# Will this change to a Trainium2 kernel pass its check?

The kernel runs 3 model parts in a row (pythia1b, helium, granmoe) on the 8 cores of one Trainium2 chip. It is written with Tile and Bass and kept as a source tree under src/, which a build step joins into one file. The check builds it, runs it in the instruction-level simulator with the race detector on, and compares the outputs with a reference. The source before the change passes.

## The change

~~~diff
--- a/src/common/setup.py
+++ b/src/common/setup.py
@@ -1,5 +1,5 @@
 from src.common import constants
-from src.common.names import BF, F32, P
+from src.common.names import ACT, BF, F32, P
 from src.common.vectors import FIRST, SECOND, Vectors
 def place(k):
     place = k.arena.place
@@ -11,6 +11,7 @@
     k.vectors = [Vectors(k, 1024, FIRST, "a"), Vectors(k, 2304, SECOND, "b")]
 def early(k):
     nc = k.nc
+    nc.scalar.preload_act_table(ACT.Sqrt)
     constants.identity(nc, k.ident[:])
     nc.vector.memset(k.eps[:, 0:1], 1e-6)
     nc.vector.memset(k.eps[:, 1:2], 1e-5)
--- a/src/pythia1b/load.py
+++ b/src/pythia1b/load.py
@@ -4,15 +4,13 @@
 def rows(k, s):
     p, x = k.py, k.ins["pythia1b_x"]
     for i in range(3):
-        for h, queue in enumerate((k.nc.scalar, k.nc.sync)):
-            cols = slice(1024 * h, 1024 * h + 1024)
-            k.stream.load(s, p.x[i], p.x[i][:, cols], x[i * P:(i + 1) * P, cols], queue)
+        k.stream.load(s, p.x[i], p.x[i][:], x[i * P:(i + 1) * P, :], k.nc.scalar)
 def angles(k):
     names = zip(k.py.angles, ("pythia1b_cos", "pythia1b_sin"))
     return [(t, t[:, :, 32 * h:32 * h + 32], k.ins[name][:, :].rearrange("(t p) n -> p t n", p=P)) for t, name in names for h in range(2)]
 def residual(k):
-    src = k.ins["pythia1b_x"][:, bass.ds(k.nc.sync.partition_id() * 256, 256)]
-    k.nc.sync.dma_start(out=k.py.xc[:], in_=src.rearrange("(t p) n -> p t n", p=P))
+    src = k.ins["pythia1b_x"][:, bass.ds(k.nc.scalar.partition_id() * 256, 256)]
+    k.nc.scalar.dma_start(out=k.py.xc[:], in_=src.rearrange("(t p) n -> p t n", p=P))
 def weights(k):
     p = k.py
     w = lambda n: k.ins["pythia1b_" + n]
--- a/src/pythia1b/norm.py
+++ b/src/pythia1b/norm.py
@@ -27,28 +27,29 @@
     evacuate.copy(k, reader, bank, done, p.xt[:, 8 * h:8 * h + 8, i * P:(i + 1) * P], bank.b.rearrange("p (c t) -> p c t", c=8))
     s.frees(bank.free, p.xt)
     s.frees(done, p.x[i])
+def scale_on_dve(k, i, h, m):
+    nc, p = k.nc, k.py
+    half = p.x[i][:, 1024 * h:1024 * h + 1024]
+    return k.dve.up(nc.vector.tensor_scalar(out=half, in0=half, scalar1=p.mv[:, i, 0:1], scalar2=p.mv[:, i, 3:4], op0=ALU.subtract, op1=ALU.mult), after=m)
 def emit(k):
     nc, p = k.nc, k.py
     act, dve = nc.scalar, nc.vector
+    scaled = []
     with Section(k) as s:
         for c in range(4):
             chunk(k, 0, c)
-        roots = [root(k, 0)]
-        scaled = []
+        m = root(k, 0)
         for i in (1, 2):
-            for c in range(4):
+            chunk(k, i, 0)
+            scaled.append(scale_on_act(k, i - 1, factors(k, i - 1, m)))
+            for c in range(1, 4):
                 chunk(k, i, c)
-                if c == 1:
-                    scaled.append(scale_on_act(k, i - 1, factors(k, i - 1, roots[-1])))
-            roots.append(root(k, i))
-            turn(k, s, i - 1, 0, scaled[i - 1], act)
-            if i == 2:
-                m = factors(k, 2, roots[2])
-                halves = [k.dve.up(dve.tensor_scalar(out=p.x[2][:, 1024 * h:1024 * h + 1024], in0=p.x[2][:, 1024 * h:1024 * h + 1024],
-                                                     scalar1=p.mv[:, 2, 0:1], scalar2=p.mv[:, 2, 3:4], op0=ALU.subtract, op1=ALU.mult), after=m) for h in range(2)]
-            turn(k, s, i - 1, 1, scaled[i - 1], (act, dve)[i - 1])
-        turn(k, s, 2, 0, halves[0], dve)
-        turn(k, s, 2, 1, halves[1], act)
+            m = root(k, i)
+        m = factors(k, 2, m)
+        halves = [scale_on_dve(k, 2, h, m) for h in range(2)]
+        for i, marks, readers in ((0, scaled[:1] * 2, (act, act)), (1, scaled[1:] * 2, (dve, dve)), (2, halves, (dve, act))):
+            for h in range(2):
+                turn(k, s, i, h, marks[h], readers[h])
         s.frees(halves[1], p.stats, p.mv)
         s.frees(scaled[1], p.mv)
 
--- a/src/pythia1b/plan.py
+++ b/src/pythia1b/plan.py
@@ -17,7 +17,7 @@
         self.mv = a("att", 5664, "mv", [P, 3, 5], F32, (1, 1))
         self.soft = a("const", 1536, "soft", [Q, 4, 4], F32, (3, 4))
         self.bias = a("const", 1600, "bias_od", [P, 2], F32, (0, 10))
-        self.xc = a("att", 0, "xc", [P, 3, 256], BF, (0, 3))
+        self.xc = a("att", 0, "xc", [P, 3, 256], BF, (2, 6))
         self.angles = [a("att", 1536 + 384 * i, f"angles{i}", [P, 3, 64], BF, (0, 1)) for i in range(2)]
         self.xct = a("att", 2304, "xct", [P, 2, ROWS], BF, (0, 10))
         self.cos = a("att", 3840, "cos", [64, ROWS], BF, (0, 2))
@@ -28,7 +28,7 @@
         self.turn = a("att", 9984, "turn", [64, 2, ROWS], F32, (2, 2))
         self.p = [a("att", 9984 + 768 * i, f"p{i}", [Q, ROWS], BF, (3, 4)) for i in range(4)]
         self.pt = [a("att", 3840, "pt_early", [P, 2, HALF], BF, (4, 4)), a("att", 13056, "pt_late", [P, 3, HALF], BF, (4, 4))]
-        self.mix = [a("att", 0, "mix_early", [P, 2, HALF], BF, (4, 9)), a("att", 4608, "mix_late", [P, 2, HALF], BF, (4, 5))]
+        self.mix = [a("att", 1536, "mix_early", [P, 2, HALF], BF, (4, 9)), a("att", 4608, "mix_late", [P, 2, HALF], BF, (4, 5))]
         self.hid = [[a("hid", 3072 * (1 - h) + 384 * f, f"hid{h}{f}", [P, HALF], BF, (4, 5) if h else (6, 9)) for f in range(FF_TILES)] for h in range(2)]
         self.part = [[a("part", 3072 * j, f"part{h}{j}", [P, 8, HALF], BF, (5, 6) if h else (9, 10)) for j in range(2)] for h in range(2)]
         self.recv = [None, [a("late", 3072 * j, f"recv1{j}", [P, 8, HALF], BF, (0, 6)) for j in range(2)]]
--- a/src/pythia1b/project.py
+++ b/src/pythia1b/project.py
@@ -1,10 +1,12 @@
 from src.common import evacuate, matmul
-from src.common.names import ALU, P
+from src.common.names import ACT, ALU, P
 from src.common.order import Section, wait
 from src.pythia1b import rotary, tables
 from src.pythia1b.config import K, ROWS, SCALE
-def affine(k, out, gain, bias, c):
+def affine(k, out, gain, bias, c, engine=None):
     nc, p = k.nc, k.py
+    if engine is nc.scalar:
+        return k.act.up(engine.activation(out=out[:, c, :], in_=p.xt[:, c, :], func=ACT.Identity, bias=k.col(bias, c), scale=k.col(gain, c)))
     return k.dve.up(nc.vector.tensor_scalar(out=out[:, c, :], in0=p.xt[:, c, :], scalar1=k.col(gain, c), scalar2=k.col(bias, c), op0=ALU.mult, op1=ALU.add))
 def side(k, s, name, m, marks=None):
     nc, p = k.nc, k.py
@@ -30,8 +32,10 @@
 def emit(k):
     p = k.py
     with Section(k) as s:
-        wait(k.nc.vector, k.vectors[0].turn(s))
-        ready = [affine(k, p.ha, "pythia1b_g_a", "pythia1b_b_a", c) for c in range(K)]
+        there = k.vectors[0].turn(s)
+        wait(k.nc.vector, there)
+        wait(k.nc.scalar, there)
+        ready = [affine(k, p.ha, "pythia1b_g_a", "pythia1b_b_a", c, k.nc.scalar if c % 3 == 2 else k.nc.vector) for c in range(K)]
         there = k.vectors[1].turn(s)
         wait(k.nc.vector, there)
         wait(k.nc.scalar, there)
@@ -48,6 +52,7 @@
         values(k, s, 1)
         done, there = values(k, s, 2)
         s.frees(hm, p.xt, p.hm)
+        s.frees(ready[14], p.xt)
         s.frees(done, p.ha, p.w_v)
         s.frees(done_k, p.w_k)
         s.frees(done_q, p.w_q)
--- a/src/schedule.py
+++ b/src/schedule.py
@@ -31,21 +31,19 @@
     with Section(k) as s:
         load.rows(k, s)
         k.stream.batch(s, k.small[0], k.vectors[0].loads(), k.nc.scalar)
-        k.stream.run(s, weights[:2])
         k.stream.batch(s, k.small[1], k.vectors[1].loads() + load.angles(k) + granmoe_load.angles(k), k.nc.sync)
-        k.stream.run(s, weights[2:])
+        k.stream.run(s, weights)
         k.stream.run(s, granmoe_load.projections(k))
-    load.residual(k)
     setup.early(k)
     norm.emit(k)
     rotation.emit(k)
     project.emit(k)
+    load.residual(k)
 def attention_and_late_rows(k):
     p = k.py
     with Section(k) as s:
         k.stream.run(s, helium_load.gate_up(k))
         scores.emit(k, s)
-        tables.residual(k, s)
         up.tiles(k, s, LATE, (0, 1))
         mix.turn(k, s, LATE)
         up.tiles(k, s, LATE, (2,))
@@ -65,6 +63,7 @@
 def late_exchange(k):
     p = k.py
     with Section(k) as s:
+        tables.residual(k, s)
         up.tiles(k, s, EARLY, (0, 1, 2))
         fold.tile(k, s, LATE, 0)
     k.x.gather_tiles(p.y[0][:], p.own[LATE][0][:])
~~~

## Review

The change moves the residual load, tile xc's lifetime and mix_early's offset, and adds a mark that frees p.xt. What is the order of phases in schedule.py?

~~~text
$ cat -n src/schedule.py | sed -n '1,80p'
1	from src.common import rows, setup
2	from src.common.exchange import Exchange
3	from src.common.kernel import Kernel
4	from src.common.order import Section
5	from src.granmoe import keys, load as granmoe_load, mix as granmoe_mix, norm as granmoe_norm, output, project as granmoe_project
6	from src.granmoe import rotation, scores as granmoe_scores
7	from src.granmoe.plan import Plan as GranmoePlan
8	from src.helium import down as helium_down, fold as helium_fold, gate, load as helium_load, norm as helium_norm
9	from src.helium.plan import Plan as HeliumPlan
10	from src.pythia1b import down, fold, load, mix, norm, project, scores, tables, up
11	from src.pythia1b.config import EARLY, LATE
12	from src.pythia1b.plan import Plan as PythiaPlan
13	EVEN, ODD = range(0, 16, 2), range(1, 16, 2)
14	def run(tc, ins, outs):
15	    k = Kernel(tc, ins, outs)
16	    setup.place(k)
17	    k.py, k.he, k.gr = PythiaPlan(k), HeliumPlan(k), GranmoePlan(k)
18	    targets = [*k.py.recv[LATE], *k.py.recv[EARLY], *k.py.y, k.he.recv, k.he.last_recv, k.gr.recv, *k.py.dram, k.he.dram]
19	    with tc.manual_schedule():
20	        k.x = Exchange(k, [t[:] if len(t.shape) < 3 or t not in (*k.py.dram, k.he.dram) else t[:, :, :] for t in targets], 14)
21	        first_rows(k)
22	        attention_and_late_rows(k)
23	        late_exchange(k)
24	        helium(k)
25	        granmoe(k)
26	        ends(k)
27	        k.x.close()
28	    k.arena.close()
29	def first_rows(k):
30	    weights = load.weights(k)
31	    with Section(k) as s:
32	        load.rows(k, s)
33	        k.stream.batch(s, k.small[0], k.vectors[0].loads(), k.nc.scalar)
34	        k.stream.run(s, weights[:2])
35	        k.stream.batch(s, k.small[1], k.vectors[1].loads() + load.angles(k) + granmoe_load.angles(k), k.nc.sync)
36	        k.stream.run(s, weights[2:])
37	        k.stream.run(s, granmoe_load.projections(k))
38	    load.residual(k)
39	    setup.early(k)
40	    norm.emit(k)
41	    rotation.emit(k)
42	    project.emit(k)
43	def attention_and_late_rows(k):
44	    p = k.py
45	    with Section(k) as s:
46	        k.stream.run(s, helium_load.gate_up(k))
47	        scores.emit(k, s)
48	        tables.residual(k, s)
49	        up.tiles(k, s, LATE, (0, 1))
50	        mix.turn(k, s, LATE)
51	        up.tiles(k, s, LATE, (2,))
52	        mix.values(k, s, LATE)
53	        up.tiles(k, s, LATE, (3,))
54	        mix.turn(k, s, EARLY)
55	        up.tiles(k, s, LATE, (4,))
56	        mix.values(k, s, EARLY)
57	        up.tiles(k, s, LATE, (5, 6, 7))
58	        s.frees(k.mark["scores"], p.q, p.k)
59	    for j, which in enumerate((EVEN, ODD)):
60	        with Section(k) as s:
61	            if j == 0:
62	                k.stream.run(s, granmoe_load.cache(k, "v"))
63	            down.tiles(k, s, LATE, which)
64	        k.x.scatter_parts(p.recv[LATE][j][:], p.part[LATE][j][:])
65	def late_exchange(k):
66	    p = k.py
67	    with Section(k) as s:
68	        up.tiles(k, s, EARLY, (0, 1, 2))
69	        fold.tile(k, s, LATE, 0)
70	    k.x.gather_tiles(p.y[0][:], p.own[LATE][0][:])
71	    with Section(k) as s:
72	        fold.tile(k, s, LATE, 1)
73	    k.x.gather_tiles(p.y[1][:], p.own[LATE][1][:])
74	    with Section(k) as s:
75	        up.tiles(k, s, EARLY, (3, 4, 5, 6, 7))
76	    with Section(k) as s:
77	        k.stream.run(s, helium_load.down(k))
78	        k.stream.run(s, granmoe_load.cache(k, "k"))
79	        k.stream.run(s, granmoe_load.output(k))
80	def helium(k):
~~~

The schedule shows load.residual before setup.early and tables.residual in attention_and_late_rows; the change moves the latter into late_exchange. This read asks how order.py hands out marks, waits and frees, and what a Section does when it begins and ends.

~~~text
$ cat -n src/common/order.py | sed -n '1,70p'
1	class Count:
2	    def __init__(self, tc, name):
3	        self.name, self.sem = name, tc.alloc_semaphore(name)
4	        self.n = 0
5	        self.entry = 0
6	        self.seen = {}
7	    def up(self, inst, after=None, by=1):
8	        if after is not None and after[1] > after[0].entry:
9	            inst.wait_op(after[0].sem, after[1] - after[0].entry, "sem-ge")
10	        inst.then_inc(self.sem, by)
11	        self.n += by
12	        return self, self.n
13	def wait(engine, *marks):
14	    for mark in marks:
15	        if mark is None:
16	            continue
17	        count, value = mark
18	        if value > count.entry and value > count.seen.get(engine, 0):
19	            engine.wait_ge(count.sem, value - count.entry)
20	            count.seen[engine] = value
21	class Section:
22	    def __init__(self, k):
23	        self.k, self.done, self.last, self.constants = k, {}, {}, {}
24	    def __enter__(self):
25	        for count in self.k.counts:
26	            count.entry = count.n
27	            count.seen = {}
28	        self.guard = self.k.tc.tile_critical(done=self.done)
29	        self.guard.__enter__()
30	        self.banks = {}
31	        self.k.section = self
32	        return self
33	    def frees(self, mark, *tensors):
34	        count, value = mark
35	        assert value > count.entry, "a mark from before this section"
36	        for t in tensors:
37	            before = self.last.get((t.name, count.name))
38	            self.last[t.name, count.name] = (count, max(value, before[1] if before else 0), t)
39	    def __exit__(self, *exc):
40	        if exc[0] is None:
41	            for bank in self.banks.values():
42	                if bank.free is not None and bank.free[1] > bank.free[0].entry:
43	                    self.frees(bank.free, bank.tensor)
44	            for count, value, t in self.last.values():
45	                self.done.setdefault((count.sem, value - count.entry), []).append(t[:])
46	            for count in self.k.counts:
47	                if count.n > count.entry:
48	                    self.done.setdefault((count.sem, count.n - count.entry), [])
49	            if self.done:
50	                self.done[next(iter(self.done))].extend(t[:] for t in self.constants.values())
51	            self.k.section = None
52	        return self.guard.__exit__(*exc)
~~~

The change moves load.residual to the scalar queue. This read asks what bank tables.py takes for the transposes of xc.

~~~text
$ cat -n src/pythia1b/tables.py | sed -n '1,40p'
1	from src.common import evacuate, transpose
2	from src.common.names import ALU, P
3	from src.pythia1b.config import ROWS
4	def angles(k, s):
5	    p = k.py
6	    for table, t in zip(p.angles, (p.cos, p.sin)):
7	        bank = k.banks.next(s)
8	        pairs = [(bank.b[0:64, i * P:(i + 1) * P], table[:, i, :]) for i in range(3)]
9	        done = transpose.into(k, bank, pairs, P)
10	        there = evacuate.copy(k, k.nc.vector, bank, done, t[:], bank.b[0:64, 0:ROWS])
11	        s.frees(done, table)
12	        s.frees(there, t)
13	    return there
14	def residual(k, s):
15	    nc, p = k.nc, k.py
16	    for j in range(2):
17	        bank = k.banks.next(s)
18	        pairs = [(bank.b[:, i * P:(i + 1) * P], p.xc[:, i, j * P:(j + 1) * P]) for i in range(3)]
19	        done = transpose.into(k, bank, pairs, P)
20	        there = evacuate.copy(k, nc.vector, bank, done, p.xct[:, j, :], bank.b[:, 0:ROWS])
21	        s.frees(done, p.xc)
22	        s.frees(there, p.xct)
23	        there = k.dve.up(nc.vector.tensor_tensor(out=p.bias[:, j:j + 1], in0=k.col("pythia1b_b_o", j), in1=k.col("pythia1b_b_down", j), op=ALU.add))
24	        s.frees(there, p.bias)
~~~

The change puts every third of the ha affines (c % 3 == 2) on the scalar engine. This read asks what project.py waits on and frees around ha, hm and xt.

~~~text
$ cat -n src/pythia1b/project.py | sed -n '1,60p'
1	from src.common import evacuate, matmul
2	from src.common.names import ALU, P
3	from src.common.order import Section, wait
4	from src.pythia1b import rotary, tables
5	from src.pythia1b.config import K, ROWS, SCALE
6	def affine(k, out, gain, bias, c):
7	    nc, p = k.nc, k.py
8	    return k.dve.up(nc.vector.tensor_scalar(out=out[:, c, :], in0=p.xt[:, c, :], scalar1=k.col(gain, c), scalar2=k.col(bias, c), op0=ALU.mult, op1=ALU.add))
9	def side(k, s, name, m, marks=None):
10	    nc, p = k.nc, k.py
11	    w, out = (p.w_k, p.k) if name == "k" else (p.w_q, p.q)
12	    bank = k.banks.next(s)
13	    wait(nc.tensor, bank.free)
14	    for c in range(K):
15	        wait(nc.tensor, marks and marks[c])
16	        inst = nc.tensor.matmul(bank.f[:, 0:ROWS], lhsT=w[:, c, m * P:(m + 1) * P], rhs=p.ha[:, c, :], start=c == 0, stop=c == K - 1)
17	    done = k.pe.up(inst)
18	    column = k.col("pythia1b_b_" + name, m)
19	    if name == "k":
20	        evacuate.add_column(k, nc.scalar, bank, done, out[:, m, :], bank.f[:, 0:ROWS], column)
21	    else:
22	        evacuate.add_then_scale(k, bank, done, out[:, m, :], bank.f[:, 0:ROWS], column, SCALE)
23	    return done, bank.free
24	def values(k, s, i):
25	    nc, p = k.nc, k.py
26	    bank = k.banks.next(s)
27	    pairs = [(p.ha[:, c, i * P:(i + 1) * P], p.w_v[:, c, :]) for c in range(K)]
28	    done = matmul.group(k, bank, bank.f[:, 0:256], pairs)
29	    return done, evacuate.copy(k, nc.scalar, bank, done, p.v[:, i, :], bank.f[:, 0:256])
30	def emit(k):
31	    p = k.py
32	    with Section(k) as s:
33	        wait(k.nc.vector, k.vectors[0].turn(s))
34	        ready = [affine(k, p.ha, "pythia1b_g_a", "pythia1b_b_a", c) for c in range(K)]
35	        there = k.vectors[1].turn(s)
36	        wait(k.nc.vector, there)
37	        wait(k.nc.scalar, there)
38	        for c in range(K):
39	            hm = affine(k, p.hm, "pythia1b_g_m", "pythia1b_b_m", c)
40	        _, k0 = side(k, s, "k", 0, ready)
41	        done_k, k1 = side(k, s, "k", 1)
42	        wait(k.nc.vector, tables.angles(k, s))
43	        _, q0 = side(k, s, "q", 0)
44	        turned_k = rotary.turn(k, s, p.k, k0)
45	        done_q, q1 = side(k, s, "q", 1)
46	        values(k, s, 0)
47	        turned_q = rotary.turn(k, s, p.q, q0)
48	        values(k, s, 1)
49	        done, there = values(k, s, 2)
50	        s.frees(hm, p.xt, p.hm)
51	        s.frees(done, p.ha, p.w_v)
52	        s.frees(done_k, p.w_k)
53	        s.frees(done_q, p.w_q)
54	        s.frees(k1, p.k)
55	        s.frees(turned_k, p.k)
56	        s.frees(turned_q, p.q, p.cos, p.sin, p.turn)
57	        s.frees(q1, p.q)
58	        s.frees(there, p.v)
59	        s.frees(done, k.swap)
~~~

tables.residual returns none of its marks; moved into late_exchange, it shares a section with fold.tile, which reads p.xct. Does fold.py wait on anything covering the writes of xct?

~~~text
$ cat -n src/pythia1b/fold.py | sed -n '1,40p'
1	from src.common import evacuate, fold
2	from src.pythia1b.config import HALF, columns
3	def tile(k, s, half, j):
4	    nc, p = k.nc, k.py
5	    bank = k.banks.next(s)
6	    recv, out = p.recv[half][j], p.own[half][j]
7	    done = fold.parts(k, bank, bank.f[:, 0:HALF], [recv[:, r, :] for r in range(8)] + [p.xct[:, j, columns(half)]])
8	    there = evacuate.add_column(k, nc.vector, bank, done, out[:], bank.f[:, 0:HALF], p.bias[:, j:j + 1])
9	    s.frees(done, recv, p.xct)
10	    s.frees(there, out, p.bias)
11	    return there
~~~

Whether xct is awaited depends on the common helpers. This grep asks where parts, into, copy, add_column, group, next, col and the bias tile are defined or used.

~~~text
$ grep -rnE 'def (parts|into|copy|add_column|add_then_scale|group|next|col|use|turn|loads|tiles|tile|columns|early)\b|p\.bias|\.bias\b|Count\(|counts|partition_id|preload_act' src
src/common/evacuate.py:3:def copy(k, engine, bank, ready, out, in_):
src/common/evacuate.py:10:def add_column(k, engine, bank, ready, out, in_, column):
src/common/evacuate.py:17:def add_then_scale(k, bank, ready, out, in_, column, factor):
src/common/transpose.py:2:def into(k, bank, pairs, rows, *marks):
src/common/banks.py:12:    def next(self, section):
src/common/stream.py:6:        self.lanes = [Count(k.tc, f"lane{i}") for i in range(LANES)]
src/common/order.py:25:        for count in self.k.counts:
src/common/order.py:46:            for count in self.k.counts:
src/common/setup.py:12:def early(k):
src/common/setup.py:24:def columns(k, name, n):
src/common/rows.py:4:def turn(k, s, own, rows, *marks):
src/common/vectors.py:17:    def loads(self):
src/common/vectors.py:20:    def turn(self, s):
src/common/fold.py:2:def parts(k, bank, out, parts_, *marks):
src/common/matmul.py:2:def group(k, bank, out, pairs, *marks):
src/common/kernel.py:11:        self.pe, self.act, self.dve, self.pool = (Count(tc, n) for n in ("pe", "act", "dve", "pool"))
src/common/kernel.py:13:        self.small = [Count(tc, f"small{i}") for i in range(2)]
src/common/kernel.py:14:        self.counts = [self.pe, self.act, self.dve, self.pool, *self.small, *self.stream.lanes]
src/common/kernel.py:17:    def col(self, name, i):
src/common/kernel.py:19:    def use(self, constant):
src/pythia1b/down.py:4:def tile(k, s, half, d):
src/pythia1b/down.py:15:def tiles(k, s, half, which):
src/pythia1b/mix.py:5:def turn(k, s, half):
src/pythia1b/norm.py:22:def turn(k, s, i, h, m, reader):
src/pythia1b/config.py:9:def columns(half):
src/pythia1b/tables.py:23:        there = k.dve.up(nc.vector.tensor_tensor(out=p.bias[:, j:j + 1], in0=k.col("pythia1b_b_o", j), in1=k.col("pythia1b_b_down", j), op=ALU.add))
src/pythia1b/tables.py:24:        s.frees(there, p.bias)
src/pythia1b/plan.py:19:        self.bias = a("const", 1600, "bias_od", [P, 2], F32, (0, 10))
src/pythia1b/fold.py:3:def tile(k, s, half, j):
src/pythia1b/fold.py:8:    there = evacuate.add_column(k, nc.vector, bank, done, out[:], bank.f[:, 0:HALF], p.bias[:, j:j + 1])
src/pythia1b/fold.py:10:    s.frees(there, out, p.bias)
src/pythia1b/up.py:5:def tile(k, s, half, f):
src/pythia1b/up.py:15:def tiles(k, s, half, which):
src/pythia1b/scores.py:4:def tile(k, s, i):
src/pythia1b/load.py:14:    src = k.ins["pythia1b_x"][:, bass.ds(k.nc.sync.partition_id() * 256, 256)]
src/pythia1b/rotary.py:5:def turn(k, s, t, there):
src/granmoe/mix.py:6:def turn(k, s, there):
src/granmoe/project.py:16:def turn(k, s, there):
src/granmoe/load.py:3:def tiles(ap):
src/helium/down.py:4:def tile(k, s, d):
(43 lines in all)
~~~

The up tiles stand between residual and fold in the changed section. This read asks which engine evacuates them.

~~~text
$ cat -n src/pythia1b/up.py | sed -n '1,40p'
1	from src.common.names import ACT, P
2	from src.common.order import wait
3	from src.common import matmul
4	from src.pythia1b.config import HALF, K, columns
5	def tile(k, s, half, f):
6	    nc, p = k.nc, k.py
7	    bank = k.banks.next(s)
8	    pairs = [(p.w_up[c // 4][:, c % 4, f * P:(f + 1) * P], p.hm[:, c, columns(half)]) for c in range(K)]
9	    done = matmul.group(k, bank, bank.f[:, 0:HALF], pairs)
10	    wait(nc.scalar, done)
11	    bank.free = k.act.up(nc.scalar.activation(out=p.hid[half][f][:], in_=bank.f[:, 0:HALF], func=ACT.Gelu_apprx_tanh, bias=k.col("pythia1b_b_up", f), scale=1.0))
12	    k.mark["hid", half, f] = bank.free
13	    s.frees(bank.free, p.hid[half][f])
14	    s.frees(done, p.hm, *p.w_up)
15	def tiles(k, s, half, which):
16	    for f in which:
17	        tile(k, s, half, f)
~~~

fold.tile passes no mark of its own to fold.parts, and up.tile evacuates on nc.scalar, so PE may read xct unwaited unless a bank's free mark covers it. How many banks cycle in banks.py?

~~~text
$ cat -n src/common/banks.py | sed -n '1,40p'
1	from src.common.names import BF, F32, P
2	class Bank:
3	    def __init__(self, nc, i):
4	        self.tensor = nc.alloc_psum_tensor(f"bank{i}", [P, 512], F32)
5	        self.f = self.tensor[:]
6	        self.b = self.tensor[:].bitcast(BF)
7	        self.free = None
8	class Banks:
9	    def __init__(self, nc):
10	        self.ring = [Bank(nc, i) for i in range(8)]
11	        self.turn = 0
12	    def next(self, section):
13	        bank = self.ring[self.turn % 8]
14	        self.turn += 1
15	        section.banks[bank.tensor.name] = bank
16	        return bank
17	    def plain(self):
18	        bank = self.ring[self.turn % 8]
19	        self.turn += 1
20	        return bank
~~~

fold.parts is the PE side of the read of xct. This read asks which marks src/common/fold.py waits on and in what order it takes its parts.

~~~text
$ cat -n src/common/fold.py | sed -n '1,30p'
1	from src.common import matmul
2	def parts(k, bank, out, parts_, *marks):
3	    return matmul.group(k, bank, out, [(k.use(k.ident)[:], part) for part in parts_], *marks)
~~~

up.tile calls matmul.group between the residual and the fold. This grep asks what src/common/matmul.py waits on, line by line.

~~~text
$ grep -rnE . src/common/matmul.py
1:from src.common.order import wait
2:def group(k, bank, out, pairs, *marks):
3:    nc = k.nc
4:    wait(nc.tensor, bank.free, *marks)
5:    last = len(pairs) - 1
6:    for i, (left, right) in enumerate(pairs):
7:        inst = nc.tensor.matmul(out, lhsT=left, rhs=right, start=i == 0, stop=i == last)
8:    return k.pe.up(inst)
~~~

The ring holds 8 banks; residual takes two, up (0, 1, 2) three, fold one, so no bank recurs, and entry marks are skipped. This grep asks where docs/ explain tile_critical, the same-engine order and the race detector.

~~~text
$ grep -rnE 'tile_critical|[Rr]ace|same engine|pipelin|in order' docs
(library or docs, not printed)
~~~

The docs grep pointed to docs/SKILL.md line 168, which names the Critical sections part of 02-tile.md. This grep asks which lines of that page speak of critical sections and their semaphores, and what they say.

~~~text
$ grep -rnE 'Critical sections|tile_critical' docs/trainium-docs/programming-models/02-tile.md
(library or docs, not printed)
~~~

Line 118 of 02-tile.md says that Tile puts in no waits between one instruction of a section's body and another, also where both run on the same engine. The open question is whether the PE read of xct in fold.tile without a wait is reported as a race.

## Verdict

1. The change moves the xc load behind project.emit onto the scalar queue, and tables.residual into the first late_exchange section, together with fold.tile(LATE, 0). It also splits the affines.
2. ACT affines: scalar waits for the vectors, PE for ready[c], and ready[14] frees xt.
3. xct: before, residual and fold lay in different sections, so Tile made fold wait for the listed value. Now both share one raw body, which gets no inner waits (02-tile.md). residual drops its marks; fold.parts gets none.
4. The section takes banks 2 + 3 + 1 = 6 of 8, so no bank.free of this section is awaited; up.tile evacuates on scalar. Thus no PE wait on dve separates the DVE copy to xct from the PE read.
5. Weightiest: steps 3 and 4, a data race on xct, even if the copy finishes earlier in time.

Forecast: data race.

## The check

~~~text
tile_stack_pythia1b_helium_granmoe.py: 48 modules, 1231 lines
E   concourse.bass_interp.WorkerRaceCondition: Worker process crashed during simulation: 2 (exit code 1), 3 (exit code 1), 4 (exit code 1), 5 (exit code 1), 6 (exit code 1), 7 (exit code 1), 8 (exit code 1)
E   Worker 2 raised bass_rust.RaceCondition: Single-core race (core 1)
E   READ(timed_kernel/xct_128) without proper synchronization with prior op WRITE(timed_kernel/xct_128) which is DVE instruction #100, but this READ is only synchronized with DVE instructions through #98.
E   Prior Instruction I-1230 : DVE TensorCopy wait:S[dve]>=91 out=[dt.bfloat16@timed_kernel/xct_128_set:[[768, 128], [1, 384]]] in=[dt.bfloat16@bank5_set:[[1024, 128], [1, 384]]]  update:S[dve]++1 layer=timed_kernel
E   Current Instruction I-1300 :  PE Matmult out=[dt.float32@bank2_set:[[512, 128], [1, 192]]] in=[dt.bfloat16@timed_kernel/xct_128_set+192:[[768, 128], [1, 192]], dt.bfloat16@timed_kernel/ident_94_set:[[128, 128], [1, 128]]] start_tensor_calc=False stop_tensor_calc=True tile_size=(128, 128) tile_position=(0, 0)  update:S[pe]++1 layer=timed_kernel
E   Prior WRITE AP: PhysicalAccessPattern(ap=[[768, 128], [1, 384]], offset=0, dtype=dt.bfloat16, dynamic_ap_info=None, memref='timed_kernel/xct_128', memsetref='timed_kernel/xct_128_set', shape_register=None, bass_ap=None)
E   Current READ AP: PhysicalAccessPattern(ap=[[768, 128], [1, 192]], offset=192, dtype=dt.bfloat16, dynamic_ap_info=None, memref='timed_kernel/xct_128', memsetref='timed_kernel/xct_128_set', shape_register=None, bass_ap=None)
E   Shadow view of prior WRITE:954
E   Shadow view of current READ:999
E   Prior Instruction Traceback:
E     File "test_sim_stack_pythia1b_helium_granmoe.py", line 1161, in test_tile_stack_pythia1b_helium_granmoe
E       _rtest()
E     File "test_sim_stack_pythia1b_helium_granmoe.py", line 867, in test_tile_stack_pythia1b_helium_granmoe
E       _ret = tile_stack_pythia1b_helium_granmoe_kernel(tc, ins, outs)
E     File "src/main.py:15, in tile_stack_pythia1b_helium_granmoe_kernel
E       schedule__run(tc, ins, outs)
E     File "src/schedule.py:23, in schedule__run
E       schedule__late_exchange(k)
E     File "src/schedule.py:66, in schedule__late_exchange
E       pythia1b_tables__residual(k, s)
E     File "src/pythia1b/tables.py:20, in pythia1b_tables__residual
E       there = common_evacuate__copy(k, nc.vector, bank, done, p.xct[:, j, :], bank.b[:, 0:pythia1b_config__ROWS])
E     File "src/common/evacuate.py:8, in common_evacuate__copy
E       bank.free = k.dve.up(engine.tensor_copy(out=out, in_=in_))
E   Current Instruction Traceback:
E     File "test_sim_stack_pythia1b_helium_granmoe.py", line 1161, in test_tile_stack_pythia1b_helium_granmoe
E       _rtest()
E     File "test_sim_stack_pythia1b_helium_granmoe.py", line 867, in test_tile_stack_pythia1b_helium_granmoe
E       _ret = tile_stack_pythia1b_helium_granmoe_kernel(tc, ins, outs)
E     File "src/main.py:15, in tile_stack_pythia1b_helium_granmoe_kernel
E       schedule__run(tc, ins, outs)
E     File "src/schedule.py:23, in schedule__run
E       schedule__late_exchange(k)
E     File "src/schedule.py:68, in schedule__late_exchange
E       pythia1b_fold__tile(k, s, pythia1b_config__LATE, 0)
E     File "src/pythia1b/fold.py:7, in pythia1b_fold__tile
E       done = common_fold__parts(k, bank, bank.f[:, 0:pythia1b_config__HALF], [recv[:, r, :] for r in range(8)] + [p.xct[:, j, pythia1b_config__columns(half)]])
E     File "src/common/fold.py:3, in common_fold__parts
E       return common_matmul__group(k, bank, out, [(k.use(k.ident)[:], part) for part in parts_], *marks)
E     File "src/common/matmul.py:7, in common_matmul__group
E       inst = nc.tensor.matmul(out, lhsT=left, rhs=right, start=i == 0, stop=i == last)
E   caused by RuntimeError: in instruction I-1300: OpDebugInfo(OpDebugInfoData { op_name: None, tensorizer_id: None, filename: Some("tile_stack_pythia1b_helium_granmoe.py"), lineno: Some(507), bass_funcname: Some("common_matmul__group"), kernel_name: Some("test_tile_stack_pythia1b_helium_granmoe:timed_kernel"), 
E   (The other workers' errors are in this exception's `raised`, and on stderr.)
1 failed
~~~

## Finding the cause

The run answered the open question: PE I-1300 reads xct without being ordered behind DVE #100, the copy in tables.residual. This look asks which errors of other workers check.log holds, and whether any names a different tile.

~~~text
$ grep -rnE 'raised|READ\(|WRITE\(|Warning|warning|Error' check.log
17:RuntimeError: in instruction I-1300: OpDebugInfo(OpDebugInfoData { op_name: None, tensorizer_id: None, filename: Some("tile_stack_pythia1b_helium_granmoe.py"), lineno: Some(507), bass_funcname: Some("common_matmul__group"), kernel_name: Some("test_tile_stack_pythia1b_helium_granmoe
83:RuntimeError: in instruction I-1300: OpDebugInfo(OpDebugInfoData { op_name: None, tensorizer_id: None, filename: Some("tile_stack_pythia1b_helium_granmoe.py"), lineno: Some(507), bass_funcname: Some("common_matmul__group"), kernel_name: Some("test_tile_stack_pythia1b_helium_granmoe
149:RuntimeError: in instruction I-1300: OpDebugInfo(OpDebugInfoData { op_name: None, tensorizer_id: None, filename: Some("tile_stack_pythia1b_helium_granmoe.py"), lineno: Some(507), bass_funcname: Some("common_matmul__group"), kernel_name: Some("test_tile_stack_pythia1b_helium_granmo
215:RuntimeError: in instruction I-1300: OpDebugInfo(OpDebugInfoData { op_name: None, tensorizer_id: None, filename: Some("tile_stack_pythia1b_helium_granmoe.py"), lineno: Some(507), bass_funcname: Some("common_matmul__group"), kernel_name: Some("test_tile_stack_pythia1b_helium_granmo
281:RuntimeError: in instruction I-1300: OpDebugInfo(OpDebugInfoData { op_name: None, tensorizer_id: None, filename: Some("tile_stack_pythia1b_helium_granmoe.py"), lineno: Some(507), bass_funcname: Some("common_matmul__group"), kernel_name: Some("test_tile_stack_pythia1b_helium_granmo
347:RuntimeError: in instruction I-1300: OpDebugInfo(OpDebugInfoData { op_name: None, tensorizer_id: None, filename: Some("tile_stack_pythia1b_helium_granmoe.py"), lineno: Some(507), bass_funcname: Some("common_matmul__group"), kernel_name: Some("test_tile_stack_pythia1b_helium_granmo
413:RuntimeError: in instruction I-1300: OpDebugInfo(OpDebugInfoData { op_name: None, tensorizer_id: None, filename: Some("tile_stack_pythia1b_helium_granmoe.py"), lineno: Some(507), bass_funcname: Some("common_matmul__group"), kernel_name: Some("test_tile_stack_pythia1b_helium_granmo
492:E   Worker 2 raised bass_rust.RaceCondition: Single-core race (core 1)
493:E   READ(timed_kernel/xct_128) without proper synchronization with prior op WRITE(timed_kernel/xct_128) which is DVE instruction #100, but this READ is only synchronized with DVE instructions through #98.
538:E   caused by RuntimeError: in instruction I-1300: OpDebugInfo(OpDebugInfoData { op_name: None, tensorizer_id: None, filename: Some("tile_stack_pythia1b_helium_granmoe.py"), lineno: Some(507), bass_funcname: Some("common_matmul__group"), kernel_name: Some("test_tile_stack_pythia1b
539:E   (The other workers' errors are in this exception's `raised`, and on stderr.)
~~~

One possible cure is a mark kept from tables.residual to fold.tile. This grep asks which keys k.mark already uses in src/, so that a new key does not meet one.

~~~text
$ grep -rnE 'mark\[' src
src/schedule.py:56:        s.frees(k.mark["scores"], p.q, p.k)
src/pythia1b/mix.py:13:    done = transpose.into(k, bank, pairs, Q, k.mark["p", 2 * half], k.mark["p", 2 * half + 1])
src/pythia1b/mix.py:22:    k.mark["pt", half] = there
src/pythia1b/mix.py:28:        done = matmul.group(k, bank, bank.f[:, 0:HALF], pairs, k.mark["pt", half])
src/pythia1b/mix.py:30:    k.mark["mix", half] = there
src/pythia1b/norm.py:5:    k.mark["stats"] = k.dve.up(k.nc.vector.bn_stats(out=k.py.stats[:, i, c, :], in_=k.py.x[i][:, 512 * c:512 * c + 512]))
src/pythia1b/norm.py:8:    m = k.dve.up(nc.vector.bn_aggr(out=p.mv[:, i, 0:2], in_=p.stats[:, i]), after=k.mark["stats"])
src/pythia1b/up.py:12:    k.mark["hid", half, f] = bank.free
src/pythia1b/scores.py:20:        k.mark["p", i], k.mark["scores"] = there, done
src/pythia1b/rotary.py:13:    k.mark["turned"] = k.dve.up(nc.vector.tensor_tensor(out=t[0:64, 0, :], in0=p.turn[:, 0, :], in1=p.turn[:, 1, :], op=ALU.add), after=bank.free)
src/pythia1b/rotary.py:14:    return k.mark["turned"]
src/granmoe/mix.py:25:    wait(nc.vector, done, k.mark["mix0"])
src/granmoe/output.py:7:    k.mark["qb0"] = k.dve.up(nc.vector.memset(p.qb[:], 0.0))
src/granmoe/output.py:8:    k.mark["mix0"] = k.dve.up(nc.vector.memset(p.mix[:], 0.0))
src/granmoe/output.py:9:    s.frees(k.mark["qb0"], p.qb)
src/granmoe/output.py:10:    s.frees(k.mark["mix0"], p.mix)
src/granmoe/project.py:34:        wait(engine, done, k.mark["qb0"])
src/helium/gate.py:22:    k.mark["g", f % 2] = there
~~~

The RuntimeErrors listed from check.log all name I-1300, and the one race message among them names xct and DVE #100; the listed k.mark keys hold no residual key. This patch asks whether one mark from tables.residual, awaited by PE in fold.tile, orders xct and bias.

The message names a PE Matmult (I-1300) from src/pythia1b/fold.py line 7 that reads xct, written by DVE #100, the tensor_copy of src/pythia1b/tables.py line 20; PE is synchronized with DVE only through #98. The change put tables.residual(k, s) at schedule.py line 66, in the section that calls fold.tile(LATE, 0) at line 68. Before, it ran in attention_and_late_rows, so Tile ordered fold behind the listed value. Between the instructions of one section's body Tile adds no waits; residual keeps no mark, fold.parts receives none, and the bank of the fold does not recur in the section, so matmul.group waits for no dve count. p.bias, written by DVE at tables.py line 23, lacks a wait before add_column in the same way.

~~~diff
--- a/src/pythia1b/fold.py
+++ b/src/pythia1b/fold.py
@@ -4,7 +4,7 @@
     nc, p = k.nc, k.py
     bank = k.banks.next(s)
     recv, out = p.recv[half][j], p.own[half][j]
-    done = fold.parts(k, bank, bank.f[:, 0:HALF], [recv[:, r, :] for r in range(8)] + [p.xct[:, j, columns(half)]])
+    done = fold.parts(k, bank, bank.f[:, 0:HALF], [recv[:, r, :] for r in range(8)] + [p.xct[:, j, columns(half)]], k.mark["residual", j])
     there = evacuate.add_column(k, nc.vector, bank, done, out[:], bank.f[:, 0:HALF], p.bias[:, j:j + 1])
     s.frees(done, recv, p.xct)
     s.frees(there, out, p.bias)
--- a/src/pythia1b/tables.py
+++ b/src/pythia1b/tables.py
@@ -22,4 +22,5 @@
         s.frees(there, p.xct)
         there = k.dve.up(nc.vector.tensor_tensor(out=p.bias[:, j:j + 1], in0=k.col("pythia1b_b_o", j), in1=k.col("pythia1b_b_down", j), op=ALU.add))
         s.frees(there, p.bias)
+        k.mark["residual", j] = there
 
~~~

The check likely passes: PE waits for the bias mark of column j, which the DVE reaches after the copy to xct, and DVE's add_column waits for PE, so bias is covered through it. In later sections the mark lies before the entry and is skipped, with Tile's own order in its place.

~~~text
tile_stack_pythia1b_helium_granmoe.py: 48 modules, 1232 lines
Relative error of output 0 in the simulator: 4.121e-03
Relative error of output 1 in the simulator: 4.894e-03
Relative error of output 2 in the simulator: 4.996e-03
1 passed
~~~

The fix was run again with one part left out at a time (lines of the changed kernel):
- src/pythia1b/fold.py:7: needed; without it: E   concourse.bass_interp.WorkerRaceCondition: Worker process crashed during simulation: 1 (exit code 1), 2 (exit code 1), 3 (exit code 1), 5 (exit code 1), 6 (exit code 1), 7 (exit code 1), 8 (exit c
- src/pythia1b/tables.py:25: needed; without it: E   KeyError: ('residual', 0)

## Why

The change moves tables.residual into the first section of late_exchange (src/schedule.py), ahead of fold.tile(LATE, 0). There DVE copies into xct (src/pythia1b/tables.py line 20) and PE reads it (src/pythia1b/fold.py line 7), but fold.parts received no mark of that copy. The check reported a RaceCondition: the PE read was synchronized with DVE through #98, while the copy was #100. With k.mark["residual", j] awaited by PE in fold.parts the check passed; without the fold.py line it raised WorkerRaceCondition again. The runs do not isolate bias: no message names it, and the added mark is its write's. In these runs PE's read of xct failed where DVE's copy shared its section unawaited, and held where the copy lay in an earlier section that listed xct through frees, or where PE awaited a later DVE mark.

Read before the verdict: src/schedule.py:1-80, src/common/order.py:1-70, src/pythia1b/tables.py:1-40, src/pythia1b/project.py:1-60, src/pythia1b/fold.py:1-40, src/pythia1b/up.py:1-40, src/common/banks.py:1-40, src/common/fold.py:1-30.
